# Will this change to a Trainium2 kernel pass its check?

The kernel runs 3 model parts in a row (ditl, santa, persimmon) on the 8 cores of one Trainium2 chip. It is written with Tile and Bass and kept as a source tree under src/, which a build step joins into one file. The check builds it, runs it in the instruction-level simulator with the race detector on, and compares the outputs with a reference. The source before the change passes.

## The change

~~~diff
--- a/src/santa/layer.py
+++ b/src/santa/layer.py
@@ -36,47 +36,52 @@
         weights.up(env, range(4))
         warm.up(env, 24, 3)
         qkv.later(env, m)
-        attention.run(env, m, out.Products(env, m, 1))
+        attention.run(env, m, out.Products(env, m, 1, (1, 3)))
         for i in range(4):
             give(cc, 3, m, 1, i)
     env.stream.behind(*(getattr(m, f"po1{n}") for n in range(4)))
     persimmon_weights.keys(env)
     at = {name: env.pack_b.at[name][0] for name in env.pack_b.at}
     env.b_up, gains = at["b_up"], (at["g_m"], at["b_m"])
-    landing = [getattr(m, f"zo0{n}")[:] for n in range(4)] + [m.h2s1[:], m.h2s0[:]]
-    with tc.collective(replica_groups=ALL, shared_outs=landing, sems=4) as cc:
-        rest, one, two = out.Products(env, m, 0), ln.Second(env, m, 1, c.power3), ln.Second(env, m, 0, c.power4)
-        out.products(env, rest, 6, 1)
-        give(cc, 0, m, 0, 0)
-        give(cc, 0, m, 0, 1)
+    landing = [getattr(m, f"zo0{n}")[:] for n in range(4)] + [m.h2s1[:], m.h2s0[:], env.y0_all[:, :, :]]
+    with tc.collective(replica_groups=ALL, shared_outs=landing, sems=5) as cc:
+        rest, one, two = out.Products(env, m, 0, (1, 3, 6, 7)), ln.Second(env, m, 1, c.power3), ln.Second(env, m, 0, c.power4)
+        out.products(env, rest, 3, 1)
         out.sums(env, m, 1, 0, x, 0)
         out.products(env, rest, 3, 1)
-        give(cc, 0, m, 0, 2)
         with section(env, "b_ln2", 0) as s:
             out.add(env, m, s, 1, 1, x)
             one.spread(s)
-            one.level(s, lambda: rest.run(s, 1))
+            one.level(s, lambda: rest.run(s, 2))
             env.nc.tensor.wait_ge(s.dve.sem, s.dve.n)
             one.turn(s, gains)
         exchange.gather(cc, 2, m.h2s1[:], m.h21[:], "R p k i -> S p R k i")
-        give(cc, 0, m, 0, 3)
-        out.sums(env, m, 0, 0, x, 1)
+        for i in range(4):
+            give(cc, 0, m, 0, i)
         env.stream.behind(m.h21)
         weights.down(env)
         persimmon.coefficients(env)
-        persimmon.turn_keys(env, range(0, 8), 0)
-        with section(env, "b_ln2b", 1) as s:
+        persimmon.turn_keys(env, range(12), 0)
+        out.add_bias(env, m, 1)
+        ffn.up(env, m, 1, 0, env.b_up)
+        env.stream.pause()
+        out.sums(env, m, 0, 0, x, 1)
+        ffn.up(env, m, 1, 1, env.b_up)
+        env.stream.pause()
+        with section(env, "b_ln2b", 0) as s:
             out.add(env, m, s, 0, 1, x)
             two.spread(s)
-        persimmon.turn_keys(env, range(8, 12), 0)
+        ffn.up(env, m, 1, 2, env.b_up)
+        env.stream.pause()
         with section(env, "b_ln2c", 1) as s:
             two.level(s)
-        out.add_bias(env, m)
-        ffn.up(env, m, 1, 0, env.b_up)
+        ffn.up(env, m, 1, 3, env.b_up)
         env.stream.pause()
-        with section(env, "b_ln2d", 1) as s:
+        with section(env, "b_ln2d", 0) as s:
             two.turn(s, gains)
         exchange.gather(cc, 3, m.h2s0[:], m.h20[:], "R p k i -> S p R k i")
+        out.add_bias(env, m, 0)
+        ditl.finish(env, cc, 4)
 def down(env, cc, slot, g, nb, between=None, then=None):
     m = env.santa
     part = ffn.down(env, m, g, nb, between)
@@ -93,13 +98,8 @@
         env.nc.sync.dma_start(out=env.outs[1][384 * g : 384 * g + 384, cols].rearrange("(r i) f -> r i f", i=48), in_=env.y1[g][nb])
 def block_1(env):
     tc, m, stream = env.tc, env.santa, env.stream
-    landing = [m.z0[:], m.z1[:], m.z2[:], m.z3[:], env.y1[1][0:2], env.y0_all[:, :, :]]
-    with tc.collective(replica_groups=ALL, shared_outs=landing, sems=7) as cc:
-        for part in range(1, 4):
-            ffn.up(env, m, 1, part, env.b_up)
-            stream.pause()
-            if part == 1:
-                ditl.finish(env, cc, 6)
+    landing = [m.z0[:], m.z1[:], m.z2[:], m.z3[:], env.y1[1][0:2]]
+    with tc.collective(replica_groups=ALL, shared_outs=landing, sems=6) as cc:
         ditl.store(env, (0,))
         for nb in range(4):
             down(env, cc, nb, 1, nb)
--- a/src/santa/out.py
+++ b/src/santa/out.py
@@ -13,12 +13,12 @@
         nc.vector.tensor_scalar_mul(m.pairs32[rows].rearrange("p (b f) -> p b f", b=2), wide(c.ident32), 0.5)
         nc.vector.tensor_copy(m.pairs16[rows].rearrange("p (b f) -> p b f", b=2), wide(c.ident))
 class Products:
-    def __init__(self, env, m, g, banks=(1, 3)):
+    def __init__(self, env, m, g, banks):
         self.env, self.m, self.g, self.banks, self.at, self.busy = env, m, g, banks, 0, {}
     def run(self, s, n):
         nc, m, g, w, mix = self.env.nc, self.m, self.g, self.env.stream.get("b_o"), (self.m.mix0, self.m.mix1)[self.g]
         for self.at in range(self.at, self.at + n):
-            nb, j, b = ORDER[self.at // 3], self.at % 3, self.banks[self.at % 2]
+            nb, j, b = ORDER[self.at // 3], self.at % 3, self.banks[self.at % len(self.banks)]
             count, value, before = self.busy.get(b, (None, 0, None))
             if before is s:
                 nc.tensor.wait_ge(count.sem, value)
@@ -58,18 +58,17 @@
 def sums(env, m, g, pair, x, which):
     with section(env, "b_x1", which) as s:
         add(env, m, s, g, pair, x)
-def add_bias(env, m):
-    nc, a, c = env.nc, env.arena, env.consts
+def add_bias(env, m, g):
+    nc, a, c, x1 = env.nc, env.arena, env.consts, (m.x10, m.x11)[g]
     with section(env, "b_bd", 0) as s:
-        for g, x1 in ((1, m.x11), (0, m.x10)):
-            for pair in range(2):
-                b, cols = 4 + 2 * (1 - g) + pair, slice(512 * pair, 512 * pair + 512)
-                for h in range(2):
-                    p = slice(64 + 32 * h, 65 + 32 * h)
-                    last = nc.tensor.matmul(a.bank(b)[64 * h : 64 * h + 64], c.ones[p, 0:64], m.brow[p, cols], start=True, stop=True)
-                nc.vector.wait_ge(s.pe.sem, s.pe.up(last))
-                s.dve.up(nc.vector.tensor_tensor(out=x1[:, cols], in0=a.bank(b), in1=x1[:, cols], op=ADD))
-                s.free(s.dve, *a.banks(b))
+        for pair in range(2):
+            b, cols = 6 + pair, slice(512 * pair, 512 * pair + 512)
+            for h in range(2):
+                p = slice(64 + 32 * h, 65 + 32 * h)
+                last = nc.tensor.matmul(a.bank(b)[64 * h : 64 * h + 64], c.ones[p, 0:64], m.brow[p, cols], start=True, stop=True)
+            nc.vector.wait_ge(s.pe.sem, s.pe.up(last))
+            s.dve.up(nc.vector.tensor_tensor(out=x1[:, cols], in0=a.bank(b), in1=x1[:, cols], op=ADD))
+            s.free(s.dve, *a.banks(b))
         s.free(s.pe, m.brow, c.ones)
-        s.free(s.dve, m.x11, m.x10)
+        s.free(s.dve, x1)
 
~~~

## Review

The change regroups collectives, moves ffn.up and add_bias, and gives out.Products explicit bank lists. Which lines of src/santa/layer.py order the old block, its sections and sends?

~~~text
$ cat -n src/santa/layer.py | sed -n '1,80p'
1	from src.common import exchange, warm
2	from src.common.section import section
3	from src.common.types import ALL
4	from src.ditl import layer as ditl
5	from src.persimmon import layer as persimmon
6	from src.persimmon import weights as persimmon_weights
7	from src.santa import attention, ffn, fold, ln, out, plan, qkv, weights
8	def load(env):
9	    env.santa = env.arena.table("b", plan.TABLE)
10	    env.pack_b = fold.load(env, env.santa)
11	    out.build(env, env.santa)
12	def early(env):
13	    nc, m = env.nc, env.santa
14	    env.pack_b.turn(nc, env.arena.bank(3), env.consts.ident)
15	    fold.bias(env, m)
16	    weights.out(env)
17	def give(cc, slot, m, g, i):
18	    nb = out.ORDER[i]
19	    zs = [getattr(m, f"zo{g}{n}")[:] for n in out.ORDER[i - 1 : i + 1]] if i % 2 else None
20	    exchange.scatter(cc, slot + i // 2, getattr(m, f"zo{g}{nb}")[:], getattr(m, f"po{g}{nb}")[:], "R (S i) t f -> S (R i) t f", i=16, wait=i % 2 == 1, acquire=zs)
21	def attention_half(env):
22	    tc, m, x, c = env.tc, env.santa, env.ditl.y, env.consts
23	    landing = [m.xs0[:], m.xs1[:], m.kvs[:]] + [getattr(m, f"zo1{n}")[:] for n in range(4)]
24	    with tc.collective(replica_groups=ALL, shared_outs=landing, sems=5) as cc:
25	        warm.up(env, 2, 7)
26	        ln.first(env, m, x)
27	        exchange.gather(cc, 0, m.xs1[:], m.xt[:, 1], "R p k i -> S p R k i")
28	        env.pack_b.out(env.nc, m.cols[:], "b_q", "b_m")
29	        fold.bias_out(env, m)
30	        qkv.keys_values(env, m)
31	        exchange.gather(cc, 1, m.kvs[:], m.kv[:], "R p k t -> S p R k t")
32	        exchange.gather(cc, 2, m.xs0[:], m.xt[:, 0], "R p k i -> S p R k i")
33	        out.load(env, m)
34	        persimmon.load(env)
35	        env.stream.behind(m.xt, m.kv)
36	        weights.up(env, range(4))
37	        warm.up(env, 24, 3)
38	        qkv.later(env, m)
39	        attention.run(env, m, out.Products(env, m, 1))
40	        for i in range(4):
41	            give(cc, 3, m, 1, i)
42	    env.stream.behind(*(getattr(m, f"po1{n}") for n in range(4)))
43	    persimmon_weights.keys(env)
44	    at = {name: env.pack_b.at[name][0] for name in env.pack_b.at}
45	    env.b_up, gains = at["b_up"], (at["g_m"], at["b_m"])
46	    landing = [getattr(m, f"zo0{n}")[:] for n in range(4)] + [m.h2s1[:], m.h2s0[:]]
47	    with tc.collective(replica_groups=ALL, shared_outs=landing, sems=4) as cc:
48	        rest, one, two = out.Products(env, m, 0), ln.Second(env, m, 1, c.power3), ln.Second(env, m, 0, c.power4)
49	        out.products(env, rest, 6, 1)
50	        give(cc, 0, m, 0, 0)
51	        give(cc, 0, m, 0, 1)
52	        out.sums(env, m, 1, 0, x, 0)
53	        out.products(env, rest, 3, 1)
54	        give(cc, 0, m, 0, 2)
55	        with section(env, "b_ln2", 0) as s:
56	            out.add(env, m, s, 1, 1, x)
57	            one.spread(s)
58	            one.level(s, lambda: rest.run(s, 1))
59	            env.nc.tensor.wait_ge(s.dve.sem, s.dve.n)
60	            one.turn(s, gains)
61	        exchange.gather(cc, 2, m.h2s1[:], m.h21[:], "R p k i -> S p R k i")
62	        give(cc, 0, m, 0, 3)
63	        out.sums(env, m, 0, 0, x, 1)
64	        env.stream.behind(m.h21)
65	        weights.down(env)
66	        persimmon.coefficients(env)
67	        persimmon.turn_keys(env, range(0, 8), 0)
68	        with section(env, "b_ln2b", 1) as s:
69	            out.add(env, m, s, 0, 1, x)
70	            two.spread(s)
71	        persimmon.turn_keys(env, range(8, 12), 0)
72	        with section(env, "b_ln2c", 1) as s:
73	            two.level(s)
74	        out.add_bias(env, m)
75	        ffn.up(env, m, 1, 0, env.b_up)
76	        env.stream.pause()
77	        with section(env, "b_ln2d", 1) as s:
78	            two.turn(s, gains)
79	        exchange.gather(cc, 3, m.h2s0[:], m.h20[:], "R p k i -> S p R k i")
80	def down(env, cc, slot, g, nb, between=None, then=None):
~~~

The change touches Products banks and splits add_bias by group. Which banks, sections and counts do the functions of src/santa/out.py use, and what does busy guard?

~~~text
$ cat -n src/santa/out.py | sed -n '1,80p'
1	from src.common import bias
2	from src.common.section import section
3	from src.common.types import ADD
4	ORDER = (0, 2, 1, 3)
5	def load(env, m):
6	    halves = [env.ins[name][h : h + 1024] for name in ("santa_b_o", "santa_b_down") for h in (0, 1024)]
7	    bias.load(env.nc.sync, m.brow, halves)
8	def build(env, m):
9	    nc, c = env.nc, env.consts
10	    for lo in (0, 64):
11	        rows = slice(lo, lo + 64)
12	        wide = lambda t: t[rows, rows].unsqueeze(1).broadcast_to([64, 2, 64])
13	        nc.vector.tensor_scalar_mul(m.pairs32[rows].rearrange("p (b f) -> p b f", b=2), wide(c.ident32), 0.5)
14	        nc.vector.tensor_copy(m.pairs16[rows].rearrange("p (b f) -> p b f", b=2), wide(c.ident))
15	class Products:
16	    def __init__(self, env, m, g, banks=(1, 3)):
17	        self.env, self.m, self.g, self.banks, self.at, self.busy = env, m, g, banks, 0, {}
18	    def run(self, s, n):
19	        nc, m, g, w, mix = self.env.nc, self.m, self.g, self.env.stream.get("b_o"), (self.m.mix0, self.m.mix1)[self.g]
20	        for self.at in range(self.at, self.at + n):
21	            nb, j, b = ORDER[self.at // 3], self.at % 3, self.banks[self.at % 2]
22	            count, value, before = self.busy.get(b, (None, 0, None))
23	            if before is s:
24	                nc.tensor.wait_ge(count.sem, value)
25	            bank, part = self.env.arena.bank(b), getattr(m, f"po{g}{nb}")
26	            for h in range(2):
27	                last = nc.tensor.matmul(bank, mix[:, h, 128 * j : 128 * j + 128], w[:, h, 512 * nb : 512 * nb + 512], start=h == 0, stop=h == 1)
28	            eng, count, copy = ((nc.scalar, s.act, nc.scalar.copy), (nc.vector, s.dve, nc.vector.tensor_copy))[self.at % 2]
29	            eng.wait_ge(s.pe.sem, s.pe.up(last))
30	            self.busy[b] = (count, count.up(copy(part[:, j, :], bank)), s)
31	            s.free(count, part, self.env.arena.psum[b])
32	        self.at += 1
33	        s.free(s.pe, mix, w)
34	def products(env, p, n, which):
35	    with section(env, "b_out", which) as s:
36	        p.run(s, n)
37	def add(env, m, s, g, pair, x):
38	    nc, c, b = env.nc, env.consts, 4 + 2 * (1 - g) + pair
39	    ps, own, cols = env.arena.bank(b), slice(64 * g, 64 * g + 64), slice(512 * pair, 512 * pair + 512)
40	    nc.tensor.matmul(ps, m.pairs16[own], x[own, cols], start=True, stop=False, skip_group_check=True)
41	    halves = [(h, slice(64 * h, 64 * h + 48)) for h in range(2)]
42	    for h, rows in halves:
43	        nc.tensor.matmul(ps[rows], c.ones[32 * h : 32 * h + 1, 0:48], m.brow[32 * h : 32 * h + 1, cols], start=False, stop=False, skip_group_check=True)
44	    zs = [getattr(m, f"zo{g}{pair + 2 * h}") for h in range(2)]
45	    for t in range(3):
46	        for h, rows in halves:
47	            last = nc.tensor.matmul(ps[rows], c.fold[:, t, :], zs[h][:, t, :], start=False, stop=t == 2, skip_group_check=True)
48	    nc.vector.wait_ge(s.pe.sem, s.pe.up(last))
49	    n = s.dve.up(nc.vector.bn_stats(out=work(m, g)[:, 6 * pair : 6 * pair + 6], in_=ps))
50	    nc.scalar.wait_ge(s.dve.sem, n)
51	    x1 = (m.x10, m.x11)[g]
52	    s.act.up(nc.scalar.copy(x1[:, cols], ps))
53	    s.free(s.pe, m.pairs16, x, m.brow, c.ones, c.fold, *zs)
54	    s.free(s.dve, m.work)
55	    s.free(s.act, x1, *env.arena.banks(b))
56	def work(m, g):
57	    return m.work[:, 32 * g : 32 * g + 32]
58	def sums(env, m, g, pair, x, which):
59	    with section(env, "b_x1", which) as s:
60	        add(env, m, s, g, pair, x)
61	def add_bias(env, m):
62	    nc, a, c = env.nc, env.arena, env.consts
63	    with section(env, "b_bd", 0) as s:
64	        for g, x1 in ((1, m.x11), (0, m.x10)):
65	            for pair in range(2):
66	                b, cols = 4 + 2 * (1 - g) + pair, slice(512 * pair, 512 * pair + 512)
67	                for h in range(2):
68	                    p = slice(64 + 32 * h, 65 + 32 * h)
69	                    last = nc.tensor.matmul(a.bank(b)[64 * h : 64 * h + 64], c.ones[p, 0:64], m.brow[p, cols], start=True, stop=True)
70	                nc.vector.wait_ge(s.pe.sem, s.pe.up(last))
71	                s.dve.up(nc.vector.tensor_tensor(out=x1[:, cols], in0=a.bank(b), in1=x1[:, cols], op=ADD))
72	                s.free(s.dve, *a.banks(b))
73	        s.free(s.pe, m.brow, c.ones)
74	        s.free(s.dve, m.x11, m.x10)
~~~

out.py shows busy waits only inside one section, add uses banks 4 to 7 by group, and the new add_bias uses 6 and 7. In the block, the sections b_ln2b and b_ln2d, with spread and turn of group 0, change their which values; b_ln2c, with level, keeps 1. In src/santa/ln.py, which engines, banks and counts do they use?

~~~text
$ cat -n src/santa/ln.py | sed -n '1,80p'
1	from src.common import norm, warm
2	from src.common.section import section
3	from src.common.types import ACT, ADD, BF16, MUL
4	from src.santa import config as cfg
5	from src.santa import out
6	def halves(ap):
7	    return ap.rearrange("p k (g i) -> p g k i", g=2)[:, :, :, 0:48]
8	def first(env, m, x):
9	    nc, c, a = env.nc, env.consts, env.arena
10	    with section(env, "b_ln1") as s:
11	        ready = norm.normalise(nc, s, m.xn[:], norm.chunks(x), m.work, 3, cfg.EPS, c.minus_half, c.power2, idle=warm.pace(env, 7))[-1]
12	        banks = norm.places(env, 0, 8)
13	        one, two = norm.turn(nc, s, banks, [m.xn[:, k:1024:8] for k in range(8)], c.ident[:], [ready] * 2)
14	        for i, (eng, up, n, lo, hi, copy) in enumerate(((nc.vector, s.dve, one, 0, 5, nc.vector.tensor_copy), (nc.scalar, s.act, two, 5, 8, nc.scalar.copy))):
15	            eng.wait_ge(s.pe.sem, n)
16	            src = halves(a.bank(i).bitcast(BF16)[:, 0 : (hi - lo) * 128].rearrange("p (k t) -> p k t", k=hi - lo))
17	            up.up(copy(m.xt[:, :, lo:hi, :], src))
18	        nc.scalar.preload_act_table(ACT.Exp)
19	        s.free(s.dve, x, m.xn, m.work, m.xt, c.power2, *a.banks(0))
20	        s.free(s.act, m.xt, *a.banks(0))
21	        s.free(s.pe, c.ident, m.xn, c.ones, c.blocks, *a.banks(7))
22	        s.free(s.pool, c.power2, c.minus_half)
23	class Second:
24	    def __init__(self, env, m, g, power):
25	        self.env, self.m, self.g, self.nc, self.w, self.power = env, m, g, env.nc, out.work(m, g), power
26	    def spread(self, s):
27	        norm.square(self.nc, s, self.w, 2)
28	        s.free(s.dve, self.m.work)
29	    def level(self, s, idle=lambda: None):
30	        m, c, g = self.m, self.env.consts, self.g
31	        x1, xn = ((m.x10, m.xn20), (m.x11, m.xn21))[g]
32	        norm.level(self.nc, s, xn[:], norm.chunks(x1), self.w, 2, cfg.EPS, c.minus_half, self.power, m.pairs32, self.env.arena.bank(0), idle)
33	        s.free(s.pe, m.pairs32)
34	        s.free(s.dve, x1, xn, m.work, self.power, *self.env.arena.banks(0))
35	        s.free(s.pool, self.power, c.minus_half)
36	    def turn(self, s, cols):
37	        nc, m, c, a, g = self.nc, self.m, self.env.consts, self.env.arena, self.g
38	        xn, h2 = ((m.xn20, m.h20), (m.xn21, m.h21))[g]
39	        for b, ks in ((0, range(0, 5)), (2, range(5, 8))):
40	            tiles = [a.bank(b).bitcast(BF16)[:, 128 * i : 128 * i + 128] for i in range(len(ks))]
41	            for dst, k in zip(tiles, ks):
42	                last = nc.tensor.transpose(dst, xn[:, 128 * k : 128 * k + 128], c.ident[:])
43	            n = s.pe.up(last)
44	            (nc.vector, nc.scalar)[b // 2].wait_ge(s.pe.sem, n)
45	            for src, k in zip(tiles, ks):
46	                for h in range(2):
47	                    tile = k + 8 * h
48	                    gain, shift = (m.cols[:, i + tile : i + tile + 1] for i in cols)
49	                    if b == 0:
50	                        s.dve.up(nc.vector.tensor_scalar(out=h2[:, tile, :], in0=src[:, 64 * h : 64 * h + 48], scalar1=gain, scalar2=shift, op0=MUL, op1=ADD))
51	                    else:
52	                        s.act.up(nc.scalar.activation(h2[:, tile, :], src[:, 64 * h : 64 * h + 48], ACT.Identity, bias=shift, scale=gain))
53	        s.free(s.pe, xn, c.ident)
54	        s.free(s.dve, h2, m.cols, *a.banks(0))
55	        s.free(s.act, h2, m.cols, *a.banks(2))
~~~

Parts 1 to 3 of ffn.up for group 1 move into the earlier collective, where part 0 already was. In src/santa/ffn.py, which banks, tiles and weights does up use?

~~~text
$ cat -n src/santa/ffn.py | sed -n '1,80p'
1	from src.common.groups import Groups
2	from src.common.section import section
3	from src.common.types import ACT, ADD
4	from src.santa import config as cfg
5	def gelu(env, m, s, g, n, bank, bias):
6	    out = getattr(m, f"hid{g}{n // 2}")[:, n % 2, :].rearrange("p (t s i) -> p s t i", t=3, s=8)
7	    return env.nc.scalar.activation(out, bank[:, 0:384].rearrange("p (s t i) -> p s t i", s=8, t=3), ACT.Gelu_apprx_tanh, bias=m.cols[:, bias + n : bias + n + 1])
8	def up(env, m, g, part, bias):
9	    nc, a, h2s = env.nc, env.arena, (m.h2s0, m.h2s1)[g]
10	    ws = [env.stream.get(f"b_up{j}") for j in range(4)]
11	    with section(env, f"b_up{g}{part}", part % 2) as s:
12	        groups = Groups(env, s, (4, 5))
13	        for n in (2 * part, 2 * part + 1):
14	            def matmuls(bank):
15	                for k in range(cfg.KT):
16	                    last = nc.tensor.matmul(bank[:, 0:384], ws[k // 4][:, k % 4, n * 128 : (n + 1) * 128], h2s[:, :, k, :], start=k == 0, stop=k == cfg.KT - 1)
17	                return last
18	            groups.run(matmuls, (nc.scalar, s.act, lambda bank: [gelu(env, m, s, g, n, bank, bias)]))
19	            s.free(s.act, a.psum[4 + n % 2])
20	        if g == 0 and part == 3:
21	            nc.scalar.preload_act_table(ACT.Exp)
22	        env.stream.go(nc.tensor)
23	        s.free(s.pe, h2s, *ws)
24	        s.free(s.act, getattr(m, f"hid{g}{part}"), m.cols)
25	def down(env, m, g, nb, between=None):
26	    nc, a, hids = env.nc, env.arena, [getattr(m, f"hid{g}{i}") for i in range(4)]
27	    part = getattr(m, f"part{g}{nb % (4, 3)[g]}")
28	    ws = [env.stream.get(f"b_down{j}") for j in range(4)]
29	    with section(env, f"b_down{g}{nb}", nb % 2) as s:
30	        groups = Groups(env, s, (6, 7) if nb % 2 == 0 else (7, 6))
31	        for t in range(3):
32	            def matmuls(bank):
33	                for k in range(cfg.HID):
34	                    last = nc.tensor.matmul(bank, hids[k // 2][:, k % 2, t * 128 : (t + 1) * 128], ws[k // 2][:, k % 2, nb * 512 : (nb + 1) * 512], start=k == 0, stop=k == cfg.HID - 1)
35	                return last
36	            groups.run(matmuls, (nc.scalar, s.act, lambda bank: [nc.scalar.copy(part[:, t, :], bank)]))
37	            if between:
38	                between(s, t)
39	            s.free(s.act, a.psum[groups.banks[t % 2]])
40	        env.stream.go(nc.tensor)
41	        s.free(s.pe, *hids, *ws)
42	        s.free(s.act, part)
43	    return part
44	def add_up(env, m, g, nb, which, b, stats=None):
45	    nc, a, fold, rows = env.nc, env.arena, env.consts.fold, slice(64 * (nb // 2), 64 * (nb // 2) + 48)
46	    z, ps, cols = getattr(m, f"z{nb}"), env.arena.bank(b), slice(nb % 2 * 512, nb % 2 * 512 + 512)
47	    y, x1 = (m.ya, m.yb)[nb % 2], (m.x10, m.x11)[g]
48	    with section(env, f"b_sum{g}{nb}", which) as s:
49	        for t in range(3):
50	            last = nc.tensor.matmul(ps[rows], fold[:, t, :], z[:, t, :], start=t == 0, stop=t == 2)
51	        if g == 0 and nb == 3:
52	            env.stream.go(nc.tensor)
53	        nc.vector.wait_ge(s.pe.sem, s.pe.up(last))
54	        n = s.dve.up(nc.vector.tensor_tensor(out=y[rows], in0=ps[rows], in1=x1[rows, cols], op=ADD))
55	        s.free(s.dve, *a.banks(b))
56	        if stats is not None:
57	            nc.vector.wait_ge(s.dve.sem, n)
58	            s.dve.up(nc.vector.bn_stats(out=stats[rows, 6 * (nb % 2) : 6 * (nb % 2) + 6], in_=y[rows]))
59	            s.free(s.dve, stats)
60	        s.free(s.pe, z, fold)
61	        s.free(s.dve, y, x1)
62	    return y[rows]
~~~

Tiles now live in a different order. In src/santa/plan.py, where do work, x10, x11, brow, po, zo and the h2 tiles lie?

~~~text
$ cat -n src/santa/plan.py | sed -n '1,80p'
1	from src.common.types import BF16, F32, KB
2	A = 4 * KB
3	T = A + 196 * KB
4	SLOTS = [A + (100 + 8 * i) * KB for i in range(12)]
5	TABLE = {
6	    "wf": ([128, 8, 512], BF16, A + 44 * KB),
7	    "ga": ([128, 2, 2, 8], BF16, A + 58 * KB + 512),
8	    "ga32": ([128, 2, 2, 8], F32, A + 58 * KB + 576),
9	    "fold": ([128, 2, 256], F32, A + 59 * KB),
10	    "rows": ([44, 128], BF16, A + 96 * KB),
11	    "cols": ([128, 44], F32, T + 6688),
12	    "bias": ([128, 4], F32, T + 6880),
13	    "work": ([128, 64], F32, A + 8 * KB),
14	    "brow": ([128, 1024], BF16, A),
15	    "xn": ([128, 1024], BF16, A + 6 * KB),
16	    "xt": ([128, 2, 8, 48], BF16, A + 40 * KB),
17	    "xs0": ([128, 8, 8, 48], BF16, A + 12 * KB),
18	    "xs1": ([128, 8, 8, 48], BF16, A + 18 * KB),
19	    "kv": ([128, 2, 96], BF16, A + 42 * KB),
20	    "kvs": ([128, 8, 2, 96], BF16, A + 64 * KB),
21	    "q": ([128, 2, 768], BF16, A + 28 * KB),
22	    "kt": ([128, 768], BF16, A + 31 * KB),
23	    "vt": ([128, 768], BF16, A + 32 * KB + 512),
24	    "v": ([128, 6, 128], BF16, A + 34 * KB),
25	    "p": ([128, 3, 768], BF16, A + 18 * KB),
26	    "pt": ([128, 2, 768], BF16, A + 24 * KB),
27	    "mixq": ([128, 2, 128], BF16, A + 52 * KB),
28	    "nm": ([128, 12], F32, A + 52 * KB + 512),
29	    "sums": ([128, 12], F32, A + 52 * KB + 576),
30	    "rec": ([128, 12], F32, A + 52 * KB + 640),
31	    "mix0": ([128, 2, 384], BF16, A + 3 * KB + 512),
32	    "mix1": ([128, 2, 384], BF16, A + 2 * KB),
33	    "pairs32": ([128, 128], F32, A + 27 * KB),
34	    "pairs16": ([128, 128], BF16, A + 27 * KB + 512),
35	    **{f"po1{i}": ([128, 3, 512], BF16, SLOTS[5 + i // 2] + i % 2 * 3 * KB) for i in range(4)},
36	    **{f"po0{i}": ([128, 3, 512], BF16, A + (18, 21, 28, 31)[i] * KB) for i in range(4)},
37	    **{f"zo{g}{i}": ([128, 3, 512], BF16, SLOTS[8 + 2 * g + i // 2] + i % 2 * 3 * KB) for g in range(2) for i in range(4)},
38	    "x11": ([128, 1024], F32, A + 12 * KB),
39	    "x10": ([128, 1024], F32, A + 16 * KB),
40	    "xn21": ([128, 1024], BF16, A + 36 * KB),
41	    "xn20": ([128, 1024], BF16, A + 38 * KB),
42	    "h21": ([128, 16, 48], BF16, A + 24 * KB),
43	    "h20": ([128, 16, 48], BF16, A + 25 * KB + 512),
44	    "h2s1": ([128, 8, 16, 48], BF16, A + 40 * KB),
45	    "h2s0": ([128, 8, 16, 48], BF16, A + 52 * KB),
46	    **{f"hid{g}{i}": ([128, 2, 384], BF16, A + (28 + 6 * g) * KB + 1536 * i) for g in range(2) for i in range(4)},
47	    **{f"part1{i}": ([128, 3, 512], BF16, A + (20, 23, 0)[i] * KB) for i in range(3)},
48	    **{f"part0{i}": ([128, 3, 512], BF16, A + (52 + 3 * i) * KB) for i in range(4)},
49	    **{f"z{i}": ([128, 3, 512], BF16, A + (64 + 3 * i) * KB) for i in range(4)},
50	    "ya": ([128, 512], BF16, A + 5 * KB),
51	    "yb": ([128, 512], BF16, A + 6 * KB),
52	}
~~~

plan.py puts hid12 at 37 to 38.5 KB, hid13 at 38.5 to 40 KB and xn20 at 38 to 40 KB past A, while the change puts up part 2 before level of group 0 and part 3 between its level and turn. Where is the arena's table defined and used?

~~~text
$ grep -rnE 'class Arena|def (table|bank|banks|place)|arena\.table|psum\b|DANGER|raw|at_offset|offset=' src
src/ditl/layer.py:26:    m = env.ditl = env.arena.table("a", plan.TABLE)
src/common/norm.py:46:def places(env, first, n):
src/common/arena.py:4:class Arena:
src/common/arena.py:11:        self.psum = [pairs[0], pairs[0], pairs[1], pairs[1], *(nc.alloc_psum_tensor(f"bank{i}", [P, 1, BANK], F32) for i in range(4, 8))]
src/common/arena.py:12:    def place(self, name, shape, dtype, at):
src/common/arena.py:17:        return self.nc.alloc_sbuf_tensor_at(name, list(shape), dtype, offset=self.base + at)
src/common/arena.py:18:    def table(self, layer, rows):
src/common/arena.py:23:    def bank(self, i, n=1):
src/common/arena.py:24:        return self.psum[i][:, :, :] if n == 2 else self.psum[i][:, i % 2 if i < 4 else 0, :]
src/common/arena.py:25:    def banks(self, *which):
src/common/arena.py:26:        return list({id(self.psum[i]): self.psum[i] for i in which}.values())
src/common/consts.py:24:    nc, c = env.nc, env.arena.table("const", TABLE)
src/santa/layer.py:9:    env.santa = env.arena.table("b", plan.TABLE)
src/santa/ffn.py:19:            s.free(s.act, a.psum[4 + n % 2])
src/santa/ffn.py:39:            s.free(s.act, a.psum[groups.banks[t % 2]])
src/santa/out.py:31:            s.free(count, part, self.env.arena.psum[b])
src/persimmon/layer.py:5:    m = env.persimmon = env.arena.table("c", plan.TABLE)
src/persimmon/values.py:29:    s.free(s.pe, v, m.px, env.arena.psum[1])
src/persimmon/rotate.py:33:def place(env, m, s):
src/build.py:181:    def place(name):
~~~

hid13 covers part of xn20. Order, refusal and stale read are the outcomes to tell apart. Which pages in docs describe overlapping tensors, stale reads, tile_critical done lists and engine order?

~~~text
$ grep -rnE 'overlap|uninit|stale|tile_critical|another tensor|in_order|priority|shared_outs' docs
(library or docs, not printed)
~~~

In src/common/norm.py, which engines do square and level use, and does level write all of xn20?

~~~text
$ cat -n src/common/norm.py | sed -n '1,75p'
1	from src.common.types import ADD, BF16, MUL, POW, SUB
2	def stats(nc, s, x, work, i):
3	    return s.dve.up(nc.vector.bn_stats(out=work[:, 6 * i : 6 * i + 6], in_=x))
4	def normalise(nc, s, out, x, work, groups, eps, minus_half, power, rows=slice(0, 128), idle=lambda count, n: None):
5	    w, at, v, r = work[rows], 6 * groups, power[rows, 0:1], power[rows, 1:2]
6	    nc.vector.wait_ge(s.dve.sem, s.dve.n)
7	    idle(s.dve, 2)
8	    n = s.dve.up(nc.vector.bn_aggr(out=w[:, at : at + 2], in_=w[:, :at]))
9	    nc.vector.wait_ge(s.dve.sem, n)
10	    n = s.dve.up(nc.vector.tensor_scalar(out=v, in0=w[:, at + 1 : at + 2], scalar1=eps, scalar2=None, op0=ADD))
11	    idle(s.dve, 4)
12	    nc.gpsimd.wait_ge(s.dve.sem, n)
13	    n = s.pool.up(nc.gpsimd.tensor_tensor(out=r, in0=v, in1=minus_half[rows], op=POW))
14	    idle(s.pool, 2)
15	    nc.vector.wait_ge(s.pool.sem, n)
16	    return [s.dve.up(nc.vector.tensor_scalar(out=out[:, i * 512 : (i + 1) * 512], in0=part, scalar1=w[:, at : at + 1], scalar2=r, op0=SUB, op1=MUL))
17	            for i, part in enumerate(x)]
18	def square(nc, s, w, groups):
19	    at = 6 * groups
20	    nc.vector.wait_ge(s.dve.sem, s.dve.n)
21	    n = s.dve.up(nc.vector.bn_aggr(out=w[:, at : at + 2], in_=w[:, :at]))
22	    nc.vector.wait_ge(s.dve.sem, n)
23	    m, v = w[:, at : at + 1], w[:, at + 1 : at + 2]
24	    s.dve.up(nc.vector.scalar_tensor_tensor(out=v, in0=m, scalar=m, in1=v, op0=MUL, op1=ADD))
25	def level(nc, s, out, x, w, groups, eps, minus_half, power, pairs, bank, idle=lambda: None):
26	    at, v, r, acts = 6 * groups, power[:, 0:1], power[:, 1:2], s.act.n
27	    mean, mean2, neg = (w[:, at + i : at + i + 1] for i in (2, 3, 4))
28	    nc.tensor.wait_ge(s.dve.sem, s.dve.n)
29	    n = s.pe.up(nc.tensor.matmul(bank[:, 0:2], pairs[:], w[:, at : at + 2], start=True, stop=True))
30	    nc.vector.wait_ge(s.pe.sem, n)
31	    step = lambda inst: nc.vector.wait_ge(s.dve.sem, s.dve.up(inst))
32	    step(nc.vector.tensor_copy(w[:, at + 2 : at + 4], bank[:, 0:2]))
33	    idle()
34	    step(nc.vector.scalar_tensor_tensor(out=neg, in0=mean, scalar=mean, in1=mean2, op0=MUL, op1=SUB))
35	    n = s.dve.up(nc.vector.tensor_scalar(out=v, in0=neg, scalar1=-1.0, scalar2=eps, op0=MUL, op1=ADD))
36	    nc.gpsimd.wait_ge(s.dve.sem, n)
37	    n = s.pool.up(nc.gpsimd.tensor_tensor(out=r, in0=v, in1=minus_half[:], op=POW))
38	    idle()
39	    nc.vector.wait_ge(s.pool.sem, n)
40	    nc.vector.wait_ge(s.act.sem, acts)
41	    for i, part in enumerate(x):
42	        s.dve.up(nc.vector.tensor_scalar(out=out[:, i * 512 : (i + 1) * 512], in0=part, scalar1=mean, scalar2=r, op0=SUB, op1=MUL))
43	    idle()
44	def chunks(x):
45	    return [x[:, i : i + 512] for i in range(0, x.shape[1], 512)]
46	def places(env, first, n):
47	    return [(env.arena.bank(first + 2 * (k // 8) + (k % 8 > 4)).bitcast(BF16)[:, at * 128 : (at + 1) * 128]) for k in range(n) for at in ((k % 8) % 5,)]
48	def turn(nc, s, banks, cols, ident, ready):
49	    for k, (dst, src) in enumerate(zip(banks, cols)):
50	        if k % 4 == 0:
51	            nc.tensor.wait_ge(s.dve.sem, ready[k // 4])
52	        last = nc.tensor.transpose(dst, src, ident)
53	        if k % 8 in (4, 7):
54	            yield s.pe.up(last)
~~~

norm.py calls idle three times in level, so rest reaches 12. What do docs say of a read of a tensor after an overlapping write?

~~~text
$ grep -rnE 'alloc_sbuf_tensor_at|overlap-kill|uninitiali[sz]ed|kills|now belongs|no longer|overwritten by' docs/trainium-docs/programming-models
(library or docs, not printed)
~~~

docs/trainium-docs/programming-models/02-tile.md lines 154 and 323 concern aliases, line 160 tensors placed by hand: what order or refusal do lines 154 and 160 give?

~~~text
$ cat -n docs/trainium-docs/programming-models/02-tile.md | sed -n '146,178p'
(library or docs, not printed)
~~~

By line 154, for sections with done=, Tile orders accesses to aliases outside a section's body and at its edges. Whether a stale read of xn20 would be reported as such depends on the simulator. Which stub lines describe reads of bytes that another tensor wrote?

~~~text
$ grep -rnE 'another tensor|other tensor'"'"'?s?|different tensor|last writer|written by (a|an)other|wrong tensor|reads? .*alias|alias.*reads?' lib/concourse
(library or docs, not printed)
~~~

The grep pointed to lib/concourse/bass_interp_rust.pyi line 462 on reading bytes of another tensor. Is that check on by default, and does it raise?

~~~text
$ cat -n lib/concourse/bass_interp_rust.pyi | sed -n '450,475p'
(library or docs, not printed)
~~~

Lines 461 to 462 show the check raises by default.

## Verdict

1. The change runs ffn.up part 2 of group 1 before two.level and part 3 between two.level and two.turn; before, layer.py lines 72-78 finished both before block_1 lines 98-99 ran parts 1-3.
2. plan.py line 46 puts hid12 at 37-38.5 KB and hid13 at 38.5-40 KB past A; line 41 puts xn20 at 38-40 KB. Part 2 writes hid12, level (ln.py 30-32) writes xn20 over its last 0.5 KB, part 3 writes hid13 over the last 1.5 KB of xn20, then turn (ln.py 41-42) transposes xn20. Chunk k=2 starts at byte 512, in hid13.
3. Tensors that alloc_sbuf_tensor_at puts onto common bytes by distinct names are aliases; for sections with done=, Tile orders accesses to them at the section's edges (02-tile.md line 154), so this is likely neither a race nor a refusal. bass_interp_rust.pyi 461-462: reading bytes last written through another tensor raises by default. This likely fires first; hid12, read by ffn.down, would follow.
4. Banks: rest uses 1, 3, 6, 7 and keeps engine parity; busy waits hold inside a section, and s.free lists the banks between sections (out.py 22-31).
5. Slot 4 fits sems=5. Gates: each up part still runs go before its pause.
6. Open: the sender-side release of po00 before x10 and the Pool order of sends were not opened; both weigh less.

Forecast: bad read.

## The check

~~~text
tile_stack_ditl_santa_persimmon.py: 50 modules, 1990 lines
E   concourse.bass_interp.WorkerFailure: Worker process crashed during simulation: 1 (exit code 1), 2 (exit code 1), 3 (exit code 1), 4 (exit code 1), 5 (exit code 1), 6 (exit code 1), 7 (exit code 1), 8 (exit code 1)
E   Worker 1 raised RuntimeError: Attempt to read data for sbuf tensor timed_kernel/b_hid12_1386 (id: 151) accessed memory that's potentially conflicting with
E     - timed_kernel/b_xn20_1375 (debug: Some(OpDebugInfo(OpDebugInfoData { op_name: None, tensorizer_id: None, filename: Some("tile_stack_ditl_santa_persimmon.py"), lineno: Some(36), bass_funcname: Some("common_arena__Arena.place"), kernel_name: Some("test_tile_stack_ditl_santa_persimmon:timed_kernel"), 
E    [len(self.mem_ids) = 226]
E   caused by RuntimeError: in instruction I-3563: OpDebugInfo(OpDebugInfoData { op_name: None, tensorizer_id: None, filename: Some("tile_stack_ditl_santa_persimmon.py"), lineno: Some(1582), bass_funcname: Some("santa_ffn__down.<locals>.matmuls"), kernel_name: Some("test_tile_stack_ditl_santa_persimmon:timed_kernel"), 
E   (The other workers' errors are in this exception's `raised`, and on stderr.)
1 failed
~~~

## Finding the cause

The message names hid12, read by ffn.down, over bytes last written as xn20; in worker 1, turn was not what raised. Moving xn20 off hid12 and hid13 needs 2 KB that are free then. Which plans place tiles from A to A + 5 KB?

~~~text
$ grep -rnE 'A\)|A \+ ?\(?[0-5],? ?\*? ?KB|A \+ [1-5] \*|\(20, 23, 0\)|^A =|^T =|A \+ \(' src
src/ditl/plan.py:2:A = 4 * KB
src/ditl/plan.py:4:    "x": ([128, 1024], BF16, A),
src/ditl/plan.py:5:    "x1": ([128, 1024], F32, A + 2 * KB),
src/ditl/plan.py:22:    **{f"hid{i}": ([128, 8, 128], BF16, A + (28 + 2 * i) * KB) for i in range(4)},
src/santa/plan.py:2:A = 4 * KB
src/santa/plan.py:3:T = A + 196 * KB
src/santa/plan.py:4:SLOTS = [A + (100 + 8 * i) * KB for i in range(12)]
src/santa/plan.py:14:    "brow": ([128, 1024], BF16, A),
src/santa/plan.py:31:    "mix0": ([128, 2, 384], BF16, A + 3 * KB + 512),
src/santa/plan.py:32:    "mix1": ([128, 2, 384], BF16, A + 2 * KB),
src/santa/plan.py:36:    **{f"po0{i}": ([128, 3, 512], BF16, A + (18, 21, 28, 31)[i] * KB) for i in range(4)},
src/santa/plan.py:46:    **{f"hid{g}{i}": ([128, 2, 384], BF16, A + (28 + 6 * g) * KB + 1536 * i) for g in range(2) for i in range(4)},
src/santa/plan.py:47:    **{f"part1{i}": ([128, 3, 512], BF16, A + (20, 23, 0)[i] * KB) for i in range(3)},
src/santa/plan.py:48:    **{f"part0{i}": ([128, 3, 512], BF16, A + (52 + 3 * i) * KB) for i in range(4)},
src/santa/plan.py:49:    **{f"z{i}": ([128, 3, 512], BF16, A + (64 + 3 * i) * KB) for i in range(4)},
src/santa/plan.py:50:    "ya": ([128, 512], BF16, A + 5 * KB),
src/persimmon/plan.py:2:A = 4 * KB
src/persimmon/plan.py:3:T = A + 196 * KB
src/persimmon/plan.py:8:    "t": ([128, 768], F32, A),
src/persimmon/plan.py:9:    "qkv": ([48, 2, 4, 64], F32, A),
src/persimmon/plan.py:10:    "qd": ([48, 4, 2, 64], BF16, A + 3 * KB),
src/persimmon/plan.py:20:    "ys": ([48, 8, 256], BF16, A),
~~~

Of src/persimmon/plan.py only lines 2, 3, 8 to 10 and 20 matched the earlier pattern, so its other lines stay open. Do those lines put a tile into the range of mix1 and mix0, 2 to 5 KB past A?

~~~text
$ cat -n src/persimmon/plan.py | sed -n '1,45p'
1	from src.common.types import BF16, F32, KB
2	A = 4 * KB
3	T = A + 196 * KB
4	TABLE = {
5	    "xn": ([128, 1024], BF16, A + 34 * KB),
6	    "h": ([128, 16, 48], BF16, A + 38 * KB),
7	    "hs": ([128, 16, 48], BF16, A + 40 * KB),
8	    "t": ([128, 768], F32, A),
9	    "qkv": ([48, 2, 4, 64], F32, A),
10	    "qd": ([48, 4, 2, 64], BF16, A + 3 * KB),
11	    "v": ([48, 4, 64], BF16, A + 39 * KB + 512),
12	    "rot": ([48, 2, 4, 64], F32, A + 26 * KB),
13	    "t2": ([48, 2, 4, 64], F32, A + 10 * KB),
14	    "sel": ([128, 192, 8], F32, A + 40 * KB),
15	    "px": ([128, 24, 9, 8], BF16, A + 46 * KB),
16	    "rec": ([128, 192], F32, A + 50 * KB),
17	    "u": ([128, 192], BF16, A + 51 * KB),
18	    "vp": ([64, 192], F32, A + 34 * KB),
19	    "mixes": ([128, 8, 2, 48], BF16, A + 36 * KB + 512),
20	    "ys": ([48, 8, 256], BF16, A),
21	    "bias": ([48, 3, 256], BF16, T),
22	    "base": ([48, 256], F32, T + 1536),
23	    "xr": ([48, 256], BF16, T + 2560),
24	    "bo": ([48, 256], BF16, T + 3072),
25	    "y": ([48, 256], BF16, T + 2560),
26	    "qm": ([128, 24, 2, 8], BF16, T + 4096),
27	    "s9": ([128, 24, 9], F32, T + 4864),
28	    "p9": ([128, 24, 9], BF16, T + 5728),
29	    "e9": ([128, 24, 9], F32, A + 34 * KB + 768),
30	    "small": ([128, 4, 32], F32, A + 35 * KB + 608),
31	    "mix": ([128, 2, 48], BF16, A + 9 * KB + 256),
32	    "gb": ([128, 2, 16], BF16, A + 9 * KB + 448),
33	    "gains": ([48, 2, 64], BF16, A + 9 * KB + 512),
34	    "angle": ([48, 2, 16], BF16, A + 9 * KB + 768),
35	    "cf": ([48, 2, 64], F32, T + 3584),
36	    "sf": ([48, 2, 32], F32, A + 8 * KB + 512),
37	    "work": ([128, 32], F32, A + 8 * KB + 768),
38	    "power": ([128, 2], F32, T + 6912 + 160),
39	    "ss": ([48, 24], F32, A + 9 * KB),
40	    "newc": ([48, 2, 4, 16], F32, T + 6176),
41	}
~~~

persimmon.coefficients runs in the same collective and calls prepare.coefficients, and load calls prepare.load. Which tiles do src/persimmon/prepare.py lines write, and do any lie where xn20 could go?

~~~text
$ cat -n src/persimmon/prepare.py | sed -n '1,45p'
1	from src.common.types import MUL
2	from src.common.weights import broadcast
3	from src.persimmon import config as cfg
4	def load(env, m):
5	    nc, ins = env.nc, env.ins
6	    for i, n in enumerate("qkv"):
7	        nc.sync.dma_start(out=m.bias[:, i, :], in_=broadcast(ins[f"persimmon_b_{n}"], 256, 48))
8	    nc.sync.dma_start(out=m.bo[:], in_=broadcast(ins["persimmon_b_o"], 256, 48))
9	    for i, n in enumerate(("persimmon_g_a", "persimmon_b_a")):
10	        nc.sync.dma_start(out=m.gb[:, i, :], in_=ins[n][:].rearrange("(p k) -> p k", k=16))
11	    for i, n in enumerate(("persimmon_g_qn", "persimmon_g_kn")):
12	        nc.sync.dma_start(out=m.gains[:, i, :], in_=broadcast(ins[n], 64, 48))
13	    for i, n in enumerate(("persimmon_cos", "persimmon_sin")):
14	        nc.sync.dma_start(out=m.angle[:, i, :], in_=ins[n][:, :].broadcast_to([48, cfg.ROPE]))
15	def coefficients(env, m):
16	    nc, n, p = env.nc, cfg.ROPE, env.nc.gpsimd
17	    nc.gpsimd.memset(m.qm[:], 0.0)
18	    both = lambda ap: ap.unsqueeze(1).broadcast_to([48, 2, n])
19	    cos, sin = both(m.angle[:, 0, :]), both(m.angle[:, 1, :])
20	    p.tensor_copy(m.cf[:, :, 2 * n :], m.gains[:, :, 2 * n :])
21	    for lo in (0, n):
22	        p.tensor_tensor(out=m.cf[:, :, lo : lo + n], in0=m.gains[:, :, lo : lo + n], in1=cos, op=MUL)
23	    p.tensor_tensor(out=m.sf[:, :, 0:n], in0=m.gains[:, :, n : 2 * n], in1=sin, op=MUL)
24	    p.tensor_scalar(out=m.sf[:, :, 0:n], in0=m.sf[:, :, 0:n], scalar1=-1.0, scalar2=None, op0=MUL)
25	    p.tensor_tensor(out=m.sf[:, :, n : 2 * n], in0=m.gains[:, :, 0:n], in1=sin, op=MUL)
~~~

mix0 and mix1 of santa lie at 2 to 5 KB past A. Which lines of src read or write them, and does any come after the last rest.run of the changed block?

~~~text
$ grep -rnE 'mix[01]\b' src
src/ditl/layer.py:54:        for g, mix in enumerate((m.mix0, m.mix1)):
src/ditl/layer.py:66:    env.stream.behind(m.mix0, m.mix1)
src/ditl/plan.py:38:    "mix0": ([128, 512], BF16, A + 58 * KB),
src/ditl/plan.py:39:    "mix1": ([128, 512], BF16, A + 59 * KB),
src/ditl/attention.py:43:        t, mix = bank.bitcast(BF16)[:, 0:512], (m.mix0, m.mix1)[g]
src/santa/plan.py:31:    "mix0": ([128, 2, 384], BF16, A + 3 * KB + 512),
src/santa/plan.py:32:    "mix1": ([128, 2, 384], BF16, A + 2 * KB),
src/santa/attention.py:57:        mix, full = (m.mix0, m.mix1)[t // 3], self.env.arena.bank(6 + i % 2).bitcast(BF16)
src/santa/out.py:19:        nc, m, g, w, mix = self.env.nc, self.m, self.g, self.env.stream.get("b_o"), (self.m.mix0, self.m.mix1)[self.g]
~~~

The patch must fit the changed block. Do lines 44 to 90 of src/santa/layer.py now show the order up part 2, level, up part 3, turn, as in the diff?

~~~text
$ cat -n src/santa/layer.py | sed -n '44,90p'
44	    at = {name: env.pack_b.at[name][0] for name in env.pack_b.at}
45	    env.b_up, gains = at["b_up"], (at["g_m"], at["b_m"])
46	    landing = [getattr(m, f"zo0{n}")[:] for n in range(4)] + [m.h2s1[:], m.h2s0[:], env.y0_all[:, :, :]]
47	    with tc.collective(replica_groups=ALL, shared_outs=landing, sems=5) as cc:
48	        rest, one, two = out.Products(env, m, 0, (1, 3, 6, 7)), ln.Second(env, m, 1, c.power3), ln.Second(env, m, 0, c.power4)
49	        out.products(env, rest, 3, 1)
50	        out.sums(env, m, 1, 0, x, 0)
51	        out.products(env, rest, 3, 1)
52	        with section(env, "b_ln2", 0) as s:
53	            out.add(env, m, s, 1, 1, x)
54	            one.spread(s)
55	            one.level(s, lambda: rest.run(s, 2))
56	            env.nc.tensor.wait_ge(s.dve.sem, s.dve.n)
57	            one.turn(s, gains)
58	        exchange.gather(cc, 2, m.h2s1[:], m.h21[:], "R p k i -> S p R k i")
59	        for i in range(4):
60	            give(cc, 0, m, 0, i)
61	        env.stream.behind(m.h21)
62	        weights.down(env)
63	        persimmon.coefficients(env)
64	        persimmon.turn_keys(env, range(12), 0)
65	        out.add_bias(env, m, 1)
66	        ffn.up(env, m, 1, 0, env.b_up)
67	        env.stream.pause()
68	        out.sums(env, m, 0, 0, x, 1)
69	        ffn.up(env, m, 1, 1, env.b_up)
70	        env.stream.pause()
71	        with section(env, "b_ln2b", 0) as s:
72	            out.add(env, m, s, 0, 1, x)
73	            two.spread(s)
74	        ffn.up(env, m, 1, 2, env.b_up)
75	        env.stream.pause()
76	        with section(env, "b_ln2c", 1) as s:
77	            two.level(s)
78	        ffn.up(env, m, 1, 3, env.b_up)
79	        env.stream.pause()
80	        with section(env, "b_ln2d", 0) as s:
81	            two.turn(s, gains)
82	        exchange.gather(cc, 3, m.h2s0[:], m.h20[:], "R p k i -> S p R k i")
83	        out.add_bias(env, m, 0)
84	        ditl.finish(env, cc, 4)
85	def down(env, cc, slot, g, nb, between=None, then=None):
86	    m = env.santa
87	    part = ffn.down(env, m, g, nb, between)
88	    if then:
89	        then(env)
90	    exchange.scatter(cc, slot, getattr(m, f"z{nb}")[:], part[:], "R (S i) t f -> S (R i) t f", i=16)
~~~

Lines 74 to 81 of src/santa/layer.py show part 2 before level and part 3 between level and turn, and out.py line 27 reads mix in Products, whose last run ends at line 55. Does xn20 at 2 to 4 KB past A clear the conflict?

The message names a matmul of ffn.down that read hid12 on bytes last written through xn20. src/santa/plan.py line 46 places hid12 at 37 to 38.5 KB and hid13 at 38.5 to 40 KB past A, and line 41 places xn20 at 38 to 40 KB. The changed src/santa/layer.py runs ffn.up part 2, which writes hid12, at line 74, and two.level, which writes xn20, at line 77. ffn.down in block_1 then reads hid12. Before the change parts 2 and 3 ran in block_1 behind two.turn, the last reader of xn20. Part 3 at line 78 lies between level and turn; turn did not raise first.

~~~diff
--- a/src/santa/plan.py
+++ b/src/santa/plan.py
@@ -38,7 +38,7 @@
     "x11": ([128, 1024], F32, A + 12 * KB),
     "x10": ([128, 1024], F32, A + 16 * KB),
     "xn21": ([128, 1024], BF16, A + 36 * KB),
-    "xn20": ([128, 1024], BF16, A + 38 * KB),
+    "xn20": ([128, 1024], BF16, A + 2 * KB),
     "h21": ([128, 16, 48], BF16, A + 24 * KB),
     "h20": ([128, 16, 48], BF16, A + 25 * KB + 512),
     "h2s1": ([128, 8, 16, 48], BF16, A + 40 * KB),
~~~

The check likely passes: xn20 then lies on mix1 and the first 0.5 KB of mix0, both read for the last time by Products before two.level, and brow ends at 2 KB while ya starts at 5 KB past A. part12 comes later, in block_1.

~~~text
tile_stack_ditl_santa_persimmon.py: 50 modules, 1990 lines
Relative error of output 0 in the simulator: 2.409e-03
Relative error of output 1 in the simulator: 4.862e-03
Relative error of output 2 in the simulator: 5.111e-03
1 passed
~~~

## Why

In src/santa/plan.py hid12 lies at 37 to 38.5 KB past A, hid13 at 38.5 to 40 KB, and xn20 lay at 38 to 40 KB. The changed src/santa/layer.py puts ffn.up part 2, which writes hid12, ahead of two.level, which writes xn20; ffn.down reads hid12 later. Worker 1 raised at that read, and its message names xn20. With xn20 alone moved to 2 KB past A, the same order passed. The move also ended the overlap with hid13, so the runs do not isolate the two overlaps.

In these runs hid12 and hid13 shared bytes with xn20 safely while its level and turn preceded parts 2 and 3 in the source; the sharing failed with these steps interleaved, and the interleaving held once xn20 lay apart from both.

Read before the verdict: src/santa/layer.py:1-80, src/santa/out.py:1-80, src/santa/ln.py:1-80, src/santa/ffn.py:1-80, src/santa/plan.py:1-80, src/common/norm.py:1-75, docs/trainium-docs/programming-models/02-tile.md:146-178, lib/concourse/bass_interp_rust.pyi:450-475.
